# Will this change to a Trainium2 kernel pass its check?

The kernel runs 3 model parts in a row (ast, sdxl, stablelm) on the 8 cores of one Trainium2 chip. It is written with Tile and Bass and kept as a source tree under src/, which a build step joins into one file. The check builds it, runs it in the instruction-level simulator with the race detector on, and compares the outputs with a reference. The source before the change passes.

## The change

~~~diff
--- a/src/ast/layer.py
+++ b/src/ast/layer.py
@@ -35,7 +35,7 @@
             tally.wait(nc.sync, mark)
             more_loads()
         v_bias = lambda u, i=i: p.cols.by_layer("b_v", i, u)[:HEAD]
-        attend(k, p, HEADS, windows=((0, 11)[i], 22, 0), v_bias=v_bias)
+        attend(k, p, HEADS, windows=((0, 8)[i], (22, 19)[i], 0), v_bias=v_bias)
         if i == 0:
             constants()
         if i == 0:
--- a/src/ast/mlp.py
+++ b/src/ast/mlp.py
@@ -63,6 +63,8 @@
         tally.wait(nc.gpsimd, tally.at)
     flat = lambda t: t.rearrange("p c n -> p (c n)")
     ex.send("sum", lambda me, to: [(flat(p.part[:]), flat(p.sums_in[:]))], distances=(1,))
+    if i == 0:
+        k.stream.window(6, (k.dve, k.dve.at), (k.act, k.act.at))
     return marks
 def own(k, p, i, seeds, x, cuts):
     nc, banks = k.nc, k.arena.banks[4:6]
@@ -73,6 +75,7 @@
     k.pe.tick(ins)
     for entry in range(ENTRIES):
         k.stream.release(f"ast{i}_down{entry}")
+    k.norm.again = 2 if cuts else 0
     tally, mark = k.exchange.got("sum")
     tally.wait(nc.tensor, mark)
     for (_, _, at, cols), bank in zip(PIECES, banks):
--- a/src/common/norm.py
+++ b/src/common/norm.py
@@ -9,34 +9,38 @@
         self.xn_free = []
         self.hT_free = []
         self.measured = 0
+        self.again = 0
         self.placed = []
     def start(self, k):
         k.pool.tick(k.nc.gpsimd.memset(self.small[:, 7:8], -0.5))
 def measure(k, src, tally, mark):
     b = k.norm
     tally.wait(k.nc.vector, mark)
-    k.dve.tick(k.nc.vector.bn_stats(b.stats[:, b.measured, :], src))
+    k.dve.tick(k.nc.vector.bn_stats(b.stats[:, b.again + b.measured, :], src))
     b.measured += 1
-def statistics(k, eps, again=0):
+    if b.measured == b.again:
+        k.dve.wait(k.nc.scalar, k.dve.at)
+        b.again_mark = k.act.tick(k.nc.scalar.copy(b.stats[:, : b.again, :], b.stats[:, b.again : 2 * b.again, :]))
+def statistics(k, eps):
     nc, b = k.nc, k.norm
-    V, n = nc.vector, b.measured
+    V, n = nc.vector, b.again + b.measured
     k.dve.wait(V, k.dve.at)
-    if again:
-        k.dve.wait(V, k.dve.tick(V.tensor_copy(b.stats[:, n : n + again, :], b.stats[:, :again, :])))
+    if b.again:
+        k.act.wait(V, b.again_mark)
     mean, var, rs = b.small[:, 0:1], b.small[:, 1:2], b.small[:, 2:3]
-    m = k.dve.tick(V.bn_aggr(b.small[:, 0:2], b.stats[:, : n + again, :].rearrange("p a b -> p (a b)")))
+    m = k.dve.tick(V.bn_aggr(b.small[:, 0:2], b.stats[:, :n, :].rearrange("p a b -> p (a b)")))
     k.dve.wait(V, m)
     k.dve.wait(nc.gpsimd, k.dve.tick(V.tensor_scalar(rs, var, eps, None, ALU.add)))
     k.pool.wait(nc.gpsimd, k.pool.at)
     k.pool.wait(V, k.pool.tick(nc.gpsimd.tensor_tensor(rs, rs, b.small[:, 7:8], op=ALU.pow)))
-    b.measured = 0
+    b.measured = b.again = 0
     return mean, rs
-def layer_norm(k, x, eps, groups, gain, shift, targets=None, out=None, cols=None, again=0, filler=None, grouped=1):
+def layer_norm(k, x, eps, groups, gain, shift, targets=None, out=None, cols=None, filler=None, grouped=1):
     nc, b = k.nc, k.norm
     out = b.hT if out is None else out
     cols = cols or slice(0, OWN)
     targets = targets or (lambda block: [block])
-    mean, rs = statistics(k, eps, again)
+    mean, rs = statistics(k, eps)
     for tally, mark in b.xn_free:
         tally.wait(nc.vector, mark)
     blocks = groups[-1][1]
--- a/src/sdxl/mlp.py
+++ b/src/sdxl/mlp.py
@@ -80,6 +80,7 @@
     k.exchange.send("sums", lambda me, to: moves, distances=(slot,), ends=lambda d: f"sums{d}")
 def collect(k, p, seeds, meanwhile):
     nc, ex = k.nc, k.exchange
+    k.norm.again = 3
     got = {slot: ex.got(f"sums{slot}") for slot in (3, 2, 1)}
     banks = k.arena.banks[0:4]
     for slot in (0, 3, 2, 1):
--- a/src/sdxl/self_attention.py
+++ b/src/sdxl/self_attention.py
@@ -13,7 +13,6 @@
         Y0_BANKS,
         GROUPS,
         targets=lambda b: [b, b + 6] if b < 4 else [b],
-        again=2,
     )
     share(k, p, norm, y0, lambda: k.warm(11, k.arena.banks[1]), buffer=p.hTq)
     memory.send(k, p, far=False)
--- a/src/stablelm/inputs.py
+++ b/src/stablelm/inputs.py
@@ -9,7 +9,7 @@
 def share(k, p, filler):
     nc, ex = k.nc, k.exchange
     odd = slice(1, 96, 2)
-    layer_norm(k, p.y1, EPS, BANKS, None, None, out=p.hT, cols=odd, again=3, filler=filler)
+    layer_norm(k, p.y1, EPS, BANKS, None, None, out=p.hT, cols=odd, filler=filler)
     for tally in (k.dve, k.act):
         tally.wait(nc.gpsimd, tally.at)
     flat = lambda t: t.rearrange("p c n -> p (c n)")
--- a/src/stablelm/layer.py
+++ b/src/stablelm/layer.py
@@ -53,7 +53,6 @@
         fold(k, p, "q", c)
     p.scaled["q"] = [(k.dve, k.dve.at), (k.act, k.act.at)]
     add_biases(k, p, bank)
-    k.warm(1, k.arena.banks[4])
 def project(k, p):
     k.stream.window(17, k.exchange.left("lm_h"))
     for pt in p.PT:
~~~

## Review

The diff moves the duplicated statistics from statistics() into measure() through k.norm.again. This look, from the names in the norm.py hunk, asks which files call measure, statistics and layer_norm, and where norm.stats, measured and again are used across src.

~~~text
$ grep -rnE 'measure\(|measured|statistics\(|layer_norm\(|again|\.stats|import.*norm|Norm\(' src
src/sdxl/self_attention.py:9:    norm = Norm(
src/sdxl/self_attention.py:16:        again=2,
src/sdxl/mlp.py:11:    norm = Norm(
src/sdxl/cross_attention.py:2:from src.common.norm import layer_norm
src/sdxl/cross_attention.py:11:    ready = layer_norm(k, p.x, EPS, NORM_BANKS, g, b, filler=lambda: (memory.turn_keys(k, p, k.arena.banks[4:6]), k.warm(6, k.arena.banks[7])))
src/common/norm.py:5:        self.stats = a.kept("stats", [OWN, 8, 6], F32)
src/common/norm.py:11:        self.measured = 0
src/common/norm.py:15:def measure(k, src, tally, mark):
src/common/norm.py:18:    k.dve.tick(k.nc.vector.bn_stats(b.stats[:, b.measured, :], src))
src/common/norm.py:19:    b.measured += 1
src/common/norm.py:20:def statistics(k, eps, again=0):
src/common/norm.py:22:    V, n = nc.vector, b.measured
src/common/norm.py:24:    if again:
src/common/norm.py:25:        k.dve.wait(V, k.dve.tick(V.tensor_copy(b.stats[:, n : n + again, :], b.stats[:, :again, :])))
src/common/norm.py:27:    m = k.dve.tick(V.bn_aggr(b.small[:, 0:2], b.stats[:, : n + again, :].rearrange("p a b -> p (a b)")))
src/common/norm.py:32:    b.measured = 0
src/common/norm.py:34:def layer_norm(k, x, eps, groups, gain, shift, targets=None, out=None, cols=None, again=0, filler=None, grouped=1):
src/common/norm.py:39:    mean, rs = statistics(k, eps, again)
src/common/mlp.py:2:from src.common.norm import layer_norm
src/common/mlp.py:22:    p.h_ready = layer_norm(k, x, c.eps, c.banks, c.gain, c.shift, out=out, filler=filler, **c.layer_norm)
src/common/residual.py:52:            measure(k, bank.ap[:OWN, a - at : z - at], k.pe, m)
src/common/residual.py:60:            measure(k, x[:, a:z], *p.x_mark)
src/ast/layer.py:15:        measure(k, p.x_in[:, a : a + 384], *loaded)
src/ast/mlp.py:10:    norm = Norm(EPS, lambda c: cols.get(("g_m", i), c), lambda c: cols.get(("b_m", i), c), NORM_BANKS, GROUPS)
src/ast/attention.py:9:    share(k, p, Norm(EPS, g, b, NORM_BANKS, GROUPS, grouped=GROUP), x, filler, buffer=p.hTq)
src/stablelm/inputs.py:4:from src.common.norm import layer_norm
src/stablelm/inputs.py:12:    layer_norm(k, p.y1, EPS, BANKS, None, None, out=p.hT, cols=odd, again=3, filler=filler)
src/stablelm/weights.py:41:    V, again, out = k.nc.vector, chunk(k, name, c + XN_CHUNKS, k.nc.vector), scaled(k, p, name, c)
src/stablelm/weights.py:46:    k.dve.tick(V.scalar_tensor_tensor(out, again, gain(p, c + XN_CHUNKS), out, ALU.mult, ALU.add))
~~~

The grep shows measure called at src/common/residual.py:52 and 60 and src/ast/layer.py:15, and stats allocated at src/common/norm.py:5 with 8 rows. This look at norm.py, the changed file, asks how small, stats and the consumers of mean are laid out and synchronised.

~~~text
$ cat -n src/common/norm.py | sed -n '1,80p'
1	from src.common.dims import ACTF, ALU, BF16, F32, OWN, P
2	class NormBuffers:
3	    def __init__(self, k):
4	        a = k.arena
5	        self.stats = a.kept("stats", [OWN, 8, 6], F32)
6	        self.small = a.kept("small", [OWN, 8], F32)
7	        self.xn = a.kept("xn", [OWN, 1280], BF16)
8	        self.hT = a.kept("hT", [P, 10, OWN], BF16)
9	        self.xn_free = []
10	        self.hT_free = []
11	        self.measured = 0
12	        self.placed = []
13	    def start(self, k):
14	        k.pool.tick(k.nc.gpsimd.memset(self.small[:, 7:8], -0.5))
15	def measure(k, src, tally, mark):
16	    b = k.norm
17	    tally.wait(k.nc.vector, mark)
18	    k.dve.tick(k.nc.vector.bn_stats(b.stats[:, b.measured, :], src))
19	    b.measured += 1
20	def statistics(k, eps, again=0):
21	    nc, b = k.nc, k.norm
22	    V, n = nc.vector, b.measured
23	    k.dve.wait(V, k.dve.at)
24	    if again:
25	        k.dve.wait(V, k.dve.tick(V.tensor_copy(b.stats[:, n : n + again, :], b.stats[:, :again, :])))
26	    mean, var, rs = b.small[:, 0:1], b.small[:, 1:2], b.small[:, 2:3]
27	    m = k.dve.tick(V.bn_aggr(b.small[:, 0:2], b.stats[:, : n + again, :].rearrange("p a b -> p (a b)")))
28	    k.dve.wait(V, m)
29	    k.dve.wait(nc.gpsimd, k.dve.tick(V.tensor_scalar(rs, var, eps, None, ALU.add)))
30	    k.pool.wait(nc.gpsimd, k.pool.at)
31	    k.pool.wait(V, k.pool.tick(nc.gpsimd.tensor_tensor(rs, rs, b.small[:, 7:8], op=ALU.pow)))
32	    b.measured = 0
33	    return mean, rs
34	def layer_norm(k, x, eps, groups, gain, shift, targets=None, out=None, cols=None, again=0, filler=None, grouped=1):
35	    nc, b = k.nc, k.norm
36	    out = b.hT if out is None else out
37	    cols = cols or slice(0, OWN)
38	    targets = targets or (lambda block: [block])
39	    mean, rs = statistics(k, eps, again)
40	    for tally, mark in b.xn_free:
41	        tally.wait(nc.vector, mark)
42	    blocks = groups[-1][1]
43	    half = (blocks + 1) // 2
44	    marks = []
45	    for a, z in ((0, half), (half, blocks)):
46	        part = slice(a * P, z * P)
47	        for at, tally, mark in b.placed:
48	            if at < z * P:
49	                tally.wait(nc.vector, mark)
50	        marks.append(k.dve.tick(nc.vector.tensor_scalar(b.xn[:, part], x[:, part], mean, rs, ALU.subtract, ALU.mult)))
51	    b.placed = []
52	    if filler:
53	        filler()
54	    turned = []
55	    banks = [k.arena.banks[i] for i in (6, 7, 4, 3)]
56	    for (a, z, _), bank in zip(groups, banks):
57	        bank.claim(nc.tensor)
58	        k.dve.wait(nc.tensor, marks[0 if z <= half else 1])
59	        for c in range(a, z):
60	            dst = bank.ap.bitcast(BF16)[:, (c - a) * OWN : (c - a + 1) * OWN]
61	            first = c // grouped * grouped * P
62	            t = nc.tensor.transpose(dst, b.xn[:, first + c % grouped : first + grouped * P : grouped], k.ident[:OWN, :OWN])
63	        turned.append(k.pe.tick(t))
64	    b.xn_free = [(k.pe, k.pe.at)]
65	    ready = []
66	    for n, ((a, z, on_act), bank, mark) in enumerate(zip(groups, banks, turned)):
67	        eng, tally = (nc.scalar, k.act) if on_act else (nc.vector, k.dve)
68	        k.pe.wait(eng, mark)
69	        for t2, m2 in b.hT_free:
70	            t2.wait(eng, m2)
71	        if gain is None:
72	            src = bank.ap.bitcast(BF16)[:, : (z - a) * OWN].rearrange("p (c n) -> p c n", n=OWN)[:, :, cols]
73	            dst = out[:, a:z, :]
74	            tally.tick(nc.scalar.copy(dst, src) if on_act else nc.vector.tensor_copy(dst, src))
75	            ready += [(n, c, tally, tally.at) for c in range(a, z)]
76	            bank.give(tally)
77	            continue
78	        for c in range(a, z):
79	            src = bank.ap.bitcast(BF16)[:, (c - a) * OWN : (c - a + 1) * OWN][:, cols]
80	            for to in targets(c):
~~~

The grep pointed to src/common/residual.py:52 and 60, and src/ast/layer.py:15, as the calls of measure. This look asks in which order and how many pieces are measured for each residual, and how measured can reach the value of again.

~~~text
$ cat -n src/common/residual.py | sed -n '1,70p'
1	from src.common.dims import ALU, F32, OWN
2	from src.common.norm import measure
3	def seed(k, bank, bias, *sources):
4	    nc = k.nc
5	    k.dve.wait(nc.tensor, k.idle_mark)
6	    bank.claim(nc.tensor)
7	    m = k.pe.tick(nc.tensor.matmul(bank.ap[:OWN, : bias.shape[-1]], lhsT=k.ones[: bias.shape[0]], rhs=bias, start=True, stop=True))
8	    k.pe.wait(nc.vector, m)
9	    for at, x in sources:
10	        out = bank.ap[:OWN, at : at + x.shape[-1]]
11	        k.dve.tick(nc.vector.tensor_tensor(out, out, x, op=ALU.add))
12	    return k.dve.at
13	def accumulate(k, bank, cols, terms):
14	    for lhsT, rhs in terms:
15	        ins = k.nc.tensor.matmul(bank.ap[:OWN, :cols], lhsT=lhsT, rhs=rhs, start=False, stop=True, skip_group_check=True)
16	    return ins
17	def project(k, p, layer, lhs, pieces, banks, seeds, phases, meanwhile=None, ready={}):
18	    nc = k.nc
19	    def part(piece, bank, these):
20	        entry, col, _, cols = piece
21	        w = k.stream.use(f"{layer}{entry}")
22	        def terms():
23	            for c in these:
24	                if c in ready:
25	                    ready[c][0].wait(nc.tensor, ready[c][1])
26	                yield lhs[:, c, :], w[:, c, col : col + cols]
27	        return accumulate(k, bank, cols, terms())
28	    for n, (these, arrival) in enumerate(phases):
29	        last = n == len(phases) - 1
30	        if last and meanwhile:
31	            meanwhile()
32	        if arrival:
33	            arrival[0].wait(nc.tensor, arrival[1])
34	        if last:
35	            break
36	        for piece, bank, mark in zip(pieces, banks, seeds):
37	            k.dve.wait(nc.tensor, mark)
38	            part(piece, bank, these)
39	    for n, (piece, bank, mark) in enumerate(zip(pieces, banks, seeds)):
40	        entry, _, at, cols = piece
41	        k.dve.wait(nc.tensor, mark)
42	        m = k.pe.tick(part(piece, bank, these))
43	        if n + 1 == len(pieces) or pieces[n + 1][0] != entry:
44	            k.stream.release(f"{layer}{entry}", m)
45	        settle(k, p, p.x, bank, at, cols)
46	def settle(k, p, x, bank, at, cols, cuts=()):
47	    nc, m = k.nc, k.pe.at
48	    edges = [at] + [c for c in cuts if at < c < at + cols] + [at + cols]
49	    rounded = x.dtype != F32
50	    if not rounded:
51	        for a, z in zip(edges, edges[1:]):
52	            measure(k, bank.ap[:OWN, a - at : z - at], k.pe, m)
53	        k.dve.wait(nc.scalar, k.dve.at)
54	    k.pe.wait(nc.scalar, m)
55	    p.x_mark = k.act, k.act.tick(nc.scalar.copy(x[:, at : at + cols], bank.ap[:OWN, :cols]))
56	    bank.give(k.act)
57	    k.norm.placed.append((at, *p.x_mark))
58	    if rounded:
59	        for a, z in zip(edges, edges[1:]):
60	            measure(k, x[:, a:z], *p.x_mark)
~~~

The norm.py hunk shows that the copy on scalar writes rows 0 to again-1, reads rows again to 2*again-1, and fires after exactly again measurements. From the sdxl/mlp.py hunk: does collect measure three pieces after setting again, and in which order?

~~~text
$ cat -n src/sdxl/mlp.py | sed -n '1,80p'
1	from src.common.dims import OWN, P
2	from src.common.heads import token_runs
3	from src.common.mlp import Mlp, Norm, hid_ready, hidden, seeds, share
4	from src.common.residual import accumulate, settle
5	from src.sdxl.config import CHUNKS, EPS, HEADS, NORM_BANKS, OWN_BLOCKS, PIECES
6	EARLY = (29, 28, 27, 26)
7	ORDER = (2, 1, 0)
8	SEEDS = {10: (0, 1), 11: (2,), 12: (3,)}
9	def mlp(k, p, after_share, steps, meanwhile):
10	    cols = p.cols
11	    norm = Norm(
12	        EPS,
13	        lambda c: cols.get("g_m", c),
14	        lambda c: cols.get("b_m", c),
15	        NORM_BANKS,
16	        (((0,), None), ((1,), "pair"), ((2, 3), "die")),
17	        lands_on=("k0", "k", "v", *HEADS.arrivals(), "memory", "past"),
18	    )
19	    c = Mlp(
20	        "sdxl",
21	        CHUNKS,
22	        OWN_BLOCKS,
23	        gated=True,
24	        bias=lambda name, m: cols.get(f"b_{name}", m),
25	        wide=("sdxl_b_down", p.wide_of("b_down")),
26	        norm=norm,
27	        entry=lambda name, m, j: (f"sdxl_{name}{m // 5}", j, m % 5),
28	        done=lambda name, m: [f"sdxl_{name}{m // 5}"] if m % 5 == 4 else [],
29	        windows={"die": 34, 25: 25},
30	    )
31	    tally, mark = p.got["past"]
32	    tally.wait(k.nc.gpsimd, mark)
33	    k.stream.ahead = 4
34	    share(k, p, norm, p.x, lambda: k.warm(9, k.arena.banks[5]))
35	    after_share()
36	    early, rest = map(list, steps)
37	    hidden(k, p, c, {unit: lambda n=n: take(early, n) for n, unit in enumerate(EARLY)})
38	    k.stream.ahead = 5
39	    k.stream.window(17, (k.pe, k.pe.at))
40	    marks = partial(k, p, rest, lambda n: seeds(k, p, c, PIECES[n : n + 1], k.arena.banks[n : n + 1]))
41	    collect(k, p, marks, meanwhile)
42	def take(work, left):
43	    count = -(-len(work) // (left + 1))
44	    for step in work[:count]:
45	        step()
46	    del work[:count]
47	def partial(k, p, steps, seeds):
48	    nc, banks = k.nc, k.arena.banks
49	    n, marks, p.part_marks = 0, [], {}
50	    for tb in ORDER:
51	        for _, _, at, cols in PIECES:
52	            bank = banks[n % 6]
53	            bank.claim(nc.tensor)
54	            for m in range(OWN_BLOCKS):
55	                hid_ready(k, p, m)
56	                w = k.stream.use(f"sdxl_down{m // 5}")
57	                lhsT = p.hid[:, m, tb * P : (tb + 1) * P]
58	                ins = nc.tensor.matmul(bank.ap[:, :cols], lhsT=lhsT, rhs=w[:, m % 5, at : at + cols], start=m == 0, stop=m == OWN_BLOCKS - 1)
59	            eng, tally = ((nc.vector, k.dve), (nc.scalar, k.act))[n % 2]
60	            k.pe.wait(eng, k.pe.tick(ins))
61	            dst, src = p.part[:, tb, at : at + cols], bank.ap[:, :cols]
62	            tally.tick(nc.vector.tensor_copy(dst, src) if tally is k.dve else nc.scalar.copy(dst, src))
63	            bank.give(tally)
64	            p.part_marks[tb, at] = tally, tally.at
65	            n += 1
66	            for piece in SEEDS.get(n, ()):
67	                marks += seeds(piece)
68	            take(steps, max(0, 9 - n))
69	        for slot in (3, 2, 1):
70	            if OWN * slot // P == tb:
71	                for tally in (k.dve, k.act):
72	                    tally.wait(nc.gpsimd, tally.at)
73	                send_slot(k, p, slot)
74	    for i in range(2):
75	        k.stream.release(f"sdxl_down{i}")
76	    return marks
77	def send_slot(k, p, slot):
78	    runs = token_runs(0, at=OWN * slot)
79	    moves = [(p.part[q : q + n, chunk, :], p.sums_in[row : row + n, slot, :]) for row, n, chunk, q in runs]
80	    k.exchange.send("sums", lambda me, to: moves, distances=(slot,), ends=lambda d: f"sums{d}")
~~~

own in src/ast/mlp.py also sets again. This look asks which pieces own settles after the assignment, with which cuts, and what stands around the window.

~~~text
$ cat -n src/ast/mlp.py | sed -n '1,80p'
1	from src.ast.config import CHUNKS, DOWN, EPS, NORM_BANKS, OWN_BLOCKS, PIECES, UP
2	from src.common.dims import OWN, P
3	from src.common.mlp import Mlp, Norm, hid_ready, hidden, seeds, share
4	from src.common.residual import accumulate, settle
5	SDXL_WRAP = 512
6	GROUPS = (((0,), None), ((1,), "pair"))
7	ENTRIES = OWN_BLOCKS // DOWN
8	def mlp(k, p, i, last, filler, after_share=None, between={}):
9	    cols = p.cols
10	    norm = Norm(EPS, lambda c: cols.get(("g_m", i), c), lambda c: cols.get(("b_m", i), c), NORM_BANKS, GROUPS)
11	    c = Mlp(
12	        f"ast{i}",
13	        CHUNKS,
14	        OWN_BLOCKS,
15	        gated=False,
16	        bias=lambda name, m: cols.get(("b_up", i), m),
17	        wide=(f"b_down{i}", p.wide_of("b_down", i)),
18	        norm=norm,
19	        entry=lambda name, m, j: (f"ast{i}_up{j // UP}", j % UP, m),
20	        done=lambda name, m: [f"ast{i}_up{n}" for n in range(CHUNKS // UP) if m == OWN_BLOCKS - 1],
21	        windows={},
22	    )
23	    share(k, p, norm, p.x, filler)
24	    k.stream.window((30, 29)[i], *k.norm.xn_free)
25	    if after_share:
26	        after_share()
27	    hidden(k, p, c, between)
28	    marks = sibling(k, p, i, lambda: seeds(k, p, c, PIECES, k.arena.banks[4:6]))
29	    own(k, p, i, marks, p.y0 if last else p.x, cuts=(SDXL_WRAP,) if last else ())
30	def terms(k, p, i, slot, at, cols, entry):
31	    for n in range(DOWN):
32	        m = DOWN * entry + n
33	        hid_ready(k, p, m)
34	        yield p.hid[:, m, slot * OWN : (slot + 1) * OWN], k.stream.use(f"ast{i}_down{entry}")[:, n, at : at + cols]
35	def sibling(k, p, i, seeds):
36	    nc, ex, banks = k.nc, k.exchange, k.arena.banks[0:2]
37	    engines = ((nc.vector, k.dve), (nc.scalar, k.act))
38	    for bank, (eng, _) in zip(banks, engines):
39	        ex.sent("sum").wait(eng, ex.sent("sum").at)
40	        bank.claim(nc.tensor)
41	    for entry in range(ENTRIES):
42	        for half, bank in enumerate(banks):
43	            for j in range(CHUNKS // 2):
44	                col = (CHUNKS // 2 * half + j) * P
45	                out = bank.ap[:, j * OWN : (j + 1) * OWN]
46	                for n in range(DOWN):
47	                    m = DOWN * entry + n
48	                    hid_ready(k, p, m)
49	                    w = k.stream.use(f"ast{i}_down{entry}")[:, n, col : col + P]
50	                    ins = nc.tensor.matmul(
51	                        out, lhsT=w, rhs=p.hid[:, m, OWN : 2 * OWN], start=(entry, j, n) == (0, 0, 0), stop=m == OWN_BLOCKS - 1, skip_group_check=True
52	                    )
53	            if (entry, half) == (0, 1):
54	                marks = seeds()
55	            if entry == ENTRIES - 1:
56	                eng, tally = engines[half]
57	                k.pe.wait(eng, k.pe.tick(ins))
58	                dst = p.part[:, CHUNKS // 2 * half : CHUNKS // 2 * (half + 1), :].rearrange("p c n -> p (c n)")
59	                src = bank.ap[:, : CHUNKS // 2 * OWN]
60	                tally.tick(nc.vector.tensor_copy(dst, src) if eng is nc.vector else nc.scalar.copy(dst, src))
61	                bank.give(tally)
62	    for _, tally in engines:
63	        tally.wait(nc.gpsimd, tally.at)
64	    flat = lambda t: t.rearrange("p c n -> p (c n)")
65	    ex.send("sum", lambda me, to: [(flat(p.part[:]), flat(p.sums_in[:]))], distances=(1,))
66	    return marks
67	def own(k, p, i, seeds, x, cuts):
68	    nc, banks = k.nc, k.arena.banks[4:6]
69	    for (_, _, at, cols), bank, mark in zip(PIECES, banks, seeds):
70	        k.dve.wait(nc.tensor, mark)
71	        for entry in range(ENTRIES):
72	            ins = accumulate(k, bank, cols, terms(k, p, i, 0, at, cols, entry))
73	    k.pe.tick(ins)
74	    for entry in range(ENTRIES):
75	        k.stream.release(f"ast{i}_down{entry}")
76	    tally, mark = k.exchange.got("sum")
77	    tally.wait(nc.tensor, mark)
78	    for (_, _, at, cols), bank in zip(PIECES, banks):
79	        for c in range(at // P, (at + cols) // P):
80	            out = bank.ap[:OWN, c * P - at : (c + 1) * P - at]
~~~

The diff edits attend windows, adds k.stream.window in src/ast/mlp.py and removes a k.warm in src/stablelm/layer.py. This look asks where window and its kin are defined and called, and where warm is defined, in all of src.

~~~text
$ grep -rnE 'window|def warm|idle_mark|def use|def release|Stream\(|stream\.add|stream\.start' src
src/sdxl/self_attention.py:36:    k.stream.window(52, p.almost)
src/sdxl/layer.py:12:    attend(k, p, HEADS, windows=(13, 26, 13), after_v=after_v, gelu=False)
src/sdxl/mlp.py:29:        windows={"die": 34, 25: 25},
src/sdxl/mlp.py:39:    k.stream.window(17, (k.pe, k.pe.at))
src/sdxl/cross_attention.py:124:    k.stream.window(52)
src/schedule.py:30:        k.stream.add(stream_order(k, a, s, q))
src/schedule.py:32:        k.stream.window(9)
src/schedule.py:40:        def warm(n=8):
src/schedule.py:65:    print("loads outside the windows:", k.stream.late)
src/common/core.py:19:        self.stream = Stream(self)
src/common/core.py:26:        self.idle_mark = self.dve.at
src/common/core.py:27:    def warm(self, n, bank, cols=512):
src/common/core.py:31:        self.dve.wait(nc.tensor, self.idle_mark)
src/common/stream.py:35:    def use(self, name, eng=None):
src/common/stream.py:44:    def use_chunk(self, name, c):
src/common/stream.py:49:    def release(self, name, mark=None):
src/common/stream.py:51:    def window(self, kilobytes, *after):
src/common/mlp.py:9:    def __init__(self, layer, chunks, blocks, gated, bias, wide, norm, entry, done, windows):
src/common/mlp.py:11:        self.bias, self.wide, self.groups, self.norm, self.entry, self.done, self.windows = bias, wide, norm.groups, norm, entry, done, windows
src/common/mlp.py:64:        if c.windows.get(got):
src/common/mlp.py:65:            k.stream.window(c.windows[got], k.exchange.left(got))
src/common/mlp.py:71:            if unit in c.windows:
src/common/mlp.py:72:                k.stream.window(c.windows[unit], (k.pe, k.pe.at))
src/common/exchange.py:65:        k.dve.wait(self.nc.gpsimd, k.idle_mark)
src/common/attend.py:5:def attend(k, p, heads, windows, after_v=None, gelu=True, v_bias=None):
src/common/attend.py:9:    k.stream.window(windows[0], *p.k_marks)
src/common/attend.py:12:        k.stream.window(windows[1], *p.v_marks)
src/common/attend.py:22:            k.stream.window(windows[2], (k.pe, k.pe.at + 8))
src/common/residual.py:5:    k.dve.wait(nc.tensor, k.idle_mark)
src/ast/layer.py:38:        attend(k, p, HEADS, windows=((0, 11)[i], 22, 0), v_bias=v_bias)
src/ast/mlp.py:21:        windows={},
src/ast/mlp.py:24:    k.stream.window((30, 29)[i], *k.norm.xn_free)
src/ast/plan.py:86:        k.dve.wait(nc.scalar, k.idle_mark)
src/ast/attention.py:20:    k.stream.window((13, 15)[i], (k.pe, k.pe.at))
src/stablelm/layer.py:58:    k.stream.window(17, k.exchange.left("lm_h"))
~~~

The lines so far show only the head of collect, in the diff: the listing of src/sdxl/mlp.py stops at send_slot, so the order of measurement is open. In ast, own loops over PIECES with SDXL_WRAP 512 as the cut when last. From collect in the diff, this look asks what it settles, in which order, and with how many pieces.

~~~text
$ cat -n src/sdxl/mlp.py | sed -n '81,110p'
81	def collect(k, p, seeds, meanwhile):
82	    nc, ex = k.nc, k.exchange
83	    got = {slot: ex.got(f"sums{slot}") for slot in (3, 2, 1)}
84	    banks = k.arena.banks[0:4]
85	    for slot in (0, 3, 2, 1):
86	        if slot == 2:
87	            meanwhile()
88	        if slot:
89	            tally, mark = got[slot]
90	            tally.wait(nc.tensor, mark)
91	        for (_, _, at, cols), bank, mark in zip(PIECES, banks, seeds):
92	            part = slice(at, at + cols)
93	            if not slot:
94	                tally, evacuated = p.part_marks[0, at]
95	                tally.wait(nc.tensor, evacuated)
96	                k.dve.wait(nc.tensor, mark)
97	            ins = accumulate(k, bank, cols, [(k.ident[:OWN, :OWN], p.sums_in[:, slot, part] if slot else p.part[:OWN, 0, part])])
98	            if slot == 1:
99	                k.pe.tick(ins)
100	                settle(k, p, p.y1, bank, at, cols, cuts=(768,))
~~~

The grep gave src/common/stream.py:51 as the definition of window, which the diff calls with 6 kilobytes and with 8 and 19 in place of 11 and 22. This look asks how window chooses and gates the loads, and what a later use waits for.

~~~text
$ cat -n src/common/stream.py | sed -n '1,80p'
1	from src.common.arena import RING
2	from src.common.dims import P
3	from src.common.tally import Tally
4	STEP = 3200
5	AHEAD = 7
6	class Entry:
7	    def __init__(self, name, chunks, *sources):
8	        self.name, self.chunks, self.sources, cols = name, chunks, [], 0
9	        for src in sources:
10	            self.sources.append((cols, src.shape[-1], src))
11	            cols += src.shape[-1]
12	        self.cols = cols
13	        self.bytes = 2 * chunks * cols
14	        self.offset = self.ap = None
15	        self.ahead = []
16	        self.steps = []
17	        self.marks = []
18	        self.freed = None
19	class Side:
20	    def __init__(self, name, emit, size):
21	        self.name, self.emit, self.bytes = name, emit, size
22	class Stream:
23	    def __init__(self, k):
24	        self.k, self.nc, self.eng = k, k.nc, k.nc.sync
25	        self.sems = [Tally(k.tc, f"load{i}") for i in range(2 * AHEAD)]
26	        self.queue, self.resident, self.by_name, self.late = [], [], {}, []
27	        self.head = 0
28	        self.steps = []
29	        self.ahead = 3
30	    def add(self, items):
31	        self.queue += items
32	        for e in items:
33	            assert e.name not in self.by_name, e.name
34	            self.by_name[e.name] = e
35	    def use(self, name, eng=None):
36	        e = self.by_name[name]
37	        while e.ap is None or e.ahead:
38	            self.late.append(self.queue[0].name)
39	            assert self._open(), f"{name}: the ring is too small for this order"
40	            self._next()
41	        for tally, mark in e.marks:
42	            tally.wait(eng or self.nc.tensor, mark)
43	        return e.ap
44	    def use_chunk(self, name, c):
45	        e = self.by_name[name]
46	        end, tally, mark = next(s for s in e.steps if s[0] > c)
47	        tally.wait(self.nc.tensor, mark)
48	        return e.ap[:, c, :]
49	    def release(self, name, mark=None):
50	        self.by_name[name].freed = self.k.pe.at if mark is None else mark
51	    def window(self, kilobytes, *after):
52	        left = 1024 * kilobytes
53	        while self.queue and self._open():
54	            e = self.queue[0]
55	            size = e.bytes if isinstance(e, Side) else e.bytes // e.chunks * (e.ahead[0].stop - e.ahead[0].start)
56	            if size > left:
57	                return
58	            for tally, mark in after:
59	                tally.wait(self.eng, mark)
60	            self._next()
61	            left -= size
62	    def _open(self):
63	        e = self.queue[0]
64	        if isinstance(e, Side) or e.ap is not None:
65	            return True
66	        at = self.head if self.head + e.bytes <= RING else 0
67	        over = [r for r in self.resident if r.offset < at + e.bytes and r.offset + r.bytes > at]
68	        if any(r.freed is None for r in over):
69	            return False
70	        e.over = [r.freed for r in over]
71	        self.resident = [r for r in self.resident if r not in over] + [e]
72	        e.offset = at
73	        flat = self.k.arena.ring[:, at // 2 : at // 2 + e.bytes // 2]
74	        e.ap = flat.rearrange("p (c m) -> p c m", c=e.chunks)
75	        step = min([max(1, STEP // (2 * e.cols)), *(src.group for _, _, src in e.sources if isinstance(src, Grouped))])
76	        e.ahead = [slice(c, min(c + step, e.chunks)) for c in range(0, e.chunks, step)]
77	        self.head = at + e.bytes
78	        return True
79	    def _next(self):
80	        e = self.queue[0]
~~~

The listings import PIECES and NORM_BANKS from config; in settle, PIECES and the cuts decide how many statistics rows are measured. This look asks for their values, and for every settle call in src that can feed measure.

~~~text
$ grep -rnE '^ *(PIECES|GROUPS|NORM_BANKS|BANKS|Y0_BANKS|CHUNKS|DOWN|OWN_BLOCKS|OWN|WRAP) = |settle\(|[^a-z_]project\(|collect\(|own\(|x_mark|y1|y0' src
src/sdxl/self_attention.py:6:WRAP = 768
src/sdxl/self_attention.py:7:def qkv(k, p, y0):
src/sdxl/self_attention.py:18:    share(k, p, norm, y0, lambda: k.warm(11, k.arena.banks[1]), buffer=p.hTq)
src/sdxl/self_attention.py:22:def out(k, p, y0):
src/sdxl/self_attention.py:26:    tally, mark = p.x_mark
src/sdxl/self_attention.py:31:                yield a - at, y0[:, a % WRAP : a % WRAP + z - a]
src/sdxl/self_attention.py:37:    ex.sent("y0").wait(nc.scalar, ex.sent("y0").at)
src/sdxl/self_attention.py:38:    project(k, p, "sdxl_o", p.mix_in, PIECES, banks, seeds, HEADS.phases(p.got))
src/sdxl/config.py:3:CHUNKS = 10
src/sdxl/config.py:4:OWN_BLOCKS = 10
src/sdxl/config.py:8:NORM_BANKS = ((0, 3, False), (3, 5, True), (5, 8, False), (8, 10, True))
src/sdxl/config.py:9:Y0_BANKS = ((0, 2, False), (2, 3, True), (3, 4, False), (4, 6, True))
src/sdxl/config.py:12:BANKS = ((0, 1, 2, 3, 6), (4, 5, 4), (0, 1, 2))
src/sdxl/config.py:14:PIECES = tuple((str(i // 2), 320 * (i % 2), 320 * i, 320) for i in range(4))
src/sdxl/layer.py:8:def attention(k, p, y0, x_mark, zeros, gather):
src/sdxl/layer.py:9:    p.x_mark, p.zeros = x_mark, zeros
src/sdxl/layer.py:10:    qkv(k, p, y0)
src/sdxl/layer.py:13:def rest(k, p, y0, after_share, steps, meanwhile):
src/sdxl/layer.py:16:    out(k, p, y0)
src/sdxl/layer.py:19:def gather(k, p, y1_all):
src/sdxl/layer.py:20:    tally, mark = p.x_mark
src/sdxl/layer.py:22:    k.exchange.send("y1", lambda me, to: [(p.y1[:, :], y1_all[me * OWN : (me + 1) * OWN, :])] if to == 0 else [])
src/sdxl/layer.py:23:    k.exchange.got("y1")
src/sdxl/mlp.py:41:    collect(k, p, marks, meanwhile)
src/sdxl/mlp.py:81:def collect(k, p, seeds, meanwhile):
src/sdxl/mlp.py:100:                settle(k, p, p.y1, bank, at, cols, cuts=(768,))
src/sdxl/plan.py:32:        self.y1 = a.kept("x", [OWN, WIDTH], BF16, tag="sdxl_y1")
src/sdxl/memory.py:39:        m = own(k, p, f"sdxl_{key}", bank.ap[:, n * OWN_KV : (n + 1) * OWN_KV])
src/sdxl/memory.py:44:def own(k, p, name, out):
src/sdxl/cross_attention.py:6:GROUPS = ((0, 4), (4, 4), (8, 2))
src/sdxl/cross_attention.py:156:    project(k, p, "sdxl_co", p.mix_in, PIECES, banks, seeds, phases, meanwhile=last, ready=p.turned)
src/schedule.py:20:    y0_all = nc.dram_tensor("y0_all", [TOKENS, 768], BF16)
src/schedule.py:21:    y1_all = nc.dram_tensor("y1_all", [TOKENS, 1280], BF16)
src/schedule.py:27:        hand_over(k, y0_all, "y0", ranks=(0,))
src/schedule.py:28:        hand_over(k, y1_all, "y1", ranks=(0,))
src/schedule.py:29:    with section(k, "first", apart=(y0_all, y1_all), late=late):
src/schedule.py:51:        sdxl.attention(k, s, a.y0, a.x_mark, a.zeros, lambda: ast.gather(k, a, y0_all))
src/schedule.py:52:        sdxl.rest(k, s, a.y0, lambda: lm.clear(k, q), lm.in_mlp(k, q), lambda: lm.early_biases(k, q))
src/schedule.py:54:        sdxl.gather(k, s, y1_all)
src/schedule.py:55:        lm.project(k, q)
(84 lines in all)
~~~

Collect measures 320, 320, 128, 192 and 320 columns, so its first three rows cover columns 0 to 767 and 3 plus 5 fills the 8 rows. window takes Side entries too; it stops when _open refuses or the next piece exceeds the kilobytes left, and makes sync wait for the marks in after before each load. How does _next pick semaphores and queues, and what does it wait for?

~~~text
$ cat -n src/common/stream.py | sed -n '79,130p'
79	    def _next(self):
80	        e = self.queue[0]
81	        if isinstance(e, Side):
82	            self.queue.pop(0)
83	            e.emit()
84	            return
85	        for freed in e.over:
86	            self.k.pe.wait(self.eng, freed)
87	        part = e.ahead.pop(0)
88	        self._step([(e.ap[p, c, at : at + n], ap) for at, n, src in e.sources for p, c, ap in parts(src, part)])
89	        e.steps.append((part.stop, *self.steps[-1]))
90	        e.marks = [s[1:] for s in e.steps[-AHEAD:]]
91	        if not e.ahead:
92	            self.queue.pop(0)
93	    def _step(self, moves):
94	        if len(self.steps) >= self.ahead:
95	            tally, mark = self.steps[-self.ahead]
96	            tally.wait(self.eng, mark)
97	        tally = self.sems[len(self.steps) % len(self.sems)]
98	        for out, in_ in moves:
99	            tally.tick(self.eng.dma_start(out=out, in_=in_), 16)
100	        self.steps.append((tally, tally.at))
101	class Grouped:
102	    def __init__(self, w, group):
103	        self.w = w.rearrange("(g p c) m -> p g c m", p=P, c=group)
104	        self.group, self.shape = group, (P, w.shape[0] // P, w.shape[-1])
105	    def parts(self, chunks):
106	        g, first = divmod(chunks.start, self.group)
107	        return [(slice(0, P), chunks, self.w[:, g, first : first + chunks.stop - chunks.start])]
108	def parts(src, chunks):
109	    return src.parts(chunks) if hasattr(src, "parts") else [(slice(0, P), chunks, src[:, chunks])]
110	def rows(w, first, chunks, col=0, cols=None):
111	    cols = w.shape[-1] if cols is None else cols
112	    return w[first * P : (first + chunks) * P, col : col + cols].rearrange("(c p) m -> p c m", p=P)
~~~

The window lines treat Side entries as opened with no ring check, so whether a Side load stays behind its guard when the windows change is open. This look asks where Side entries and Entry names are built, and where ahead is set.

~~~text
$ grep -rnE 'Side\(|Entry\(|Grouped\(|\.ahead = |def stream_order|RING =|more_loads|nc\.sync|k\.again|loads outside|^UP =|^DOWN =|^PIECES =|^OWN_BLOCKS =|^CHUNKS =' src
src/sdxl/self_attention.py:35:    k.stream.ahead = 5
src/sdxl/config.py:3:CHUNKS = 10
src/sdxl/config.py:4:OWN_BLOCKS = 10
src/sdxl/config.py:14:PIECES = tuple((str(i // 2), 320 * (i % 2), 320 * i, 320) for i in range(4))
src/sdxl/mlp.py:33:    k.stream.ahead = 4
src/sdxl/mlp.py:38:    k.stream.ahead = 5
src/sdxl/plan.py:12:    return [Entry(f"sdxl_{key}{i}", CHUNKS, rows(w, 0, CHUNKS, 640 * i, 640)) for i in range(2)]
src/sdxl/plan.py:14:    return [Entry(f"sdxl_{key}", MEM_CHUNKS, Grouped(k.ins[f"sdxl_w_{key}"], MEM_CHUNKS)) for key in ("ck", "cv")]
src/sdxl/plan.py:17:    out = [Entry("sdxl_kq", CHUNKS, *k_q_v[:2]), Entry("sdxl_v", CHUNKS, k_q_v[2])]
src/sdxl/plan.py:18:    out += [Entry(f"sdxl_o{i}", CHUNKS, HeadRows(k.ins["sdxl_w_o"], HEADS, 640 * i, 640)) for i in range(2)]
src/sdxl/plan.py:23:            out.append(Entry(f"sdxl_{key}{i}", CHUNKS, rows(k.ins[f"sdxl_w_{key}"], 0, CHUNKS, 640 * i, 640)))
src/sdxl/plan.py:24:    out += [Entry(f"sdxl_down{i}", 5, rows(k.ins["sdxl_w_down"], 5 * i, 5)) for i in range(2)]
src/sdxl/plan.py:66:            Side("mem", lambda: k.side("mem", self.mem[:], k.ins["sdxl_mem"][:, :]), 4096),
src/sdxl/plan.py:77:            k.dve.wait(nc.sync, k.dve.at)
src/schedule.py:31:        k.stream.ahead = 5
src/schedule.py:45:        def more_loads():
src/schedule.py:46:            s.cols.load(nc.sync)
src/schedule.py:47:            q.cols.load(nc.sync)
src/schedule.py:48:            q.load_angles(k, nc.sync)
src/schedule.py:50:        ast.run(k, a, warm, constants, more_loads, stages, s)
src/schedule.py:64:        store(tc, out, rows, nc.sync if t < 2 else nc.scalar)
src/schedule.py:65:    print("loads outside the windows:", k.stream.late)
src/schedule.py:66:def stream_order(k, a, s, q):
src/schedule.py:72:            (queue or tc.nc.sync).dma_start(out=out, in_=src)
src/common/arena.py:3:RING = 91 * 1024
src/common/core.py:38:        self.loads[name].tick((queue or self.nc.sync).dma_start(out=out, in_=in_), 16)
src/common/stream.py:15:        self.ahead = []
src/common/stream.py:24:        self.k, self.nc, self.eng = k, k.nc, k.nc.sync
src/common/stream.py:29:        self.ahead = 3
src/common/stream.py:76:        e.ahead = [slice(c, min(c + step, e.chunks)) for c in range(0, e.chunks, step)]
src/common/attend.py:8:    k.stream.ahead = 4
src/common/attend.py:11:        k.stream.ahead = 6
src/ast/config.py:4:CHUNKS = 6
src/ast/config.py:5:OWN_BLOCKS = 12
src/ast/config.py:6:DOWN = 6
src/ast/config.py:7:UP = 3
src/ast/config.py:8:PIECES = (("", 0, 0, 384), ("", 384, 384, 384))
src/ast/layer.py:9:def run(k, p, warm, constants, more_loads, stages, sdxl):
src/ast/layer.py:35:            tally.wait(nc.sync, mark)
src/ast/layer.py:36:            more_loads()
(52 lines in all)
~~~

The last result put a Side named mem at src/sdxl/plan.py:66 and a sync wait at line 77; _next emits a Side without a ring wait, and _step waits for the step self.ahead back. Is the tile that mem writes shared with an ast tile, and which wait guards it if the new 6 kilobyte window runs it sooner?

~~~text
$ cat -n src/sdxl/plan.py | sed -n '8,84p'
8	COLUMN_KEYS = ("g_a", "b_a", "g_c", "b_c", "g_m", "b_m", "b_gate", "b_up")
9	WIDE_KEYS = ("b_o", "b_co", "b_down")
10	def halves(k, key):
11	    w = k.ins[f"sdxl_w_{key}"]
12	    return [Entry(f"sdxl_{key}{i}", CHUNKS, rows(w, 0, CHUNKS, 640 * i, 640)) for i in range(2)]
13	def memory_weights(k):
14	    return [Entry(f"sdxl_{key}", MEM_CHUNKS, Grouped(k.ins[f"sdxl_w_{key}"], MEM_CHUNKS)) for key in ("ck", "cv")]
15	def weights(k):
16	    k_q_v = [rows(k.ins[f"sdxl_w_{key}"], 0, CHUNKS) for key in "kqv"]
17	    out = [Entry("sdxl_kq", CHUNKS, *k_q_v[:2]), Entry("sdxl_v", CHUNKS, k_q_v[2])]
18	    out += [Entry(f"sdxl_o{i}", CHUNKS, HeadRows(k.ins["sdxl_w_o"], HEADS, 640 * i, 640)) for i in range(2)]
19	    for key in ("cq", "co"):
20	        out += halves(k, key)
21	    for i in range(2):
22	        for key in ("gate", "up"):
23	            out.append(Entry(f"sdxl_{key}{i}", CHUNKS, rows(k.ins[f"sdxl_w_{key}"], 0, CHUNKS, 640 * i, 640)))
24	    out += [Entry(f"sdxl_down{i}", 5, rows(k.ins["sdxl_w_down"], 5 * i, 5)) for i in range(2)]
25	    return out
26	class Plan:
27	    def __init__(self, k, ast):
28	        a = k.arena
29	        self.got = ast.got
30	        self.cols = self.columns(k)
31	        self.x = a.kept("x", [OWN, WIDTH], F32, tag="sdxl_x")
32	        self.y1 = a.kept("x", [OWN, WIDTH], BF16, tag="sdxl_y1")
33	        self.wide = a.kept("wide", [P, len(WIDE_KEYS) - 1, WIDTH], BF16, tag="sdxl_wide")
34	        self.b_down = a.kept("b_down", [1, WIDTH], BF16)
35	        self.hTq, self.h_pair_read = a.shared("sdxl_hTq", [P, DIE, CHUNKS, OWN], BF16), None
36	        self.h_flat = a.shared("h_flat", [P, CHUNKS, UNIT], BF16, tag="sdxl_h_flat")
37	        self.Q, self.K, self.V, self.PT, self.mixn, self.mix_in = ast.Q, ast.K, ast.V, ast.PT, ast.mixn, ast.mix_in
38	        self.maxima = ast.maxima
39	        self.mixT = a.shared("mixT", [P, 3 * UNIT], BF16, tag="sdxl_mixT")
40	        self.mem = a.shared("mem", [MEM, MEM_CHUNKS * P], BF16)
41	        self.memT = a.kept("memT", [P, MEM_CHUNKS, MEM], BF16)
42	        self.kv_own = a.kept("kvc", [MEM, 2 * OWN_KV], BF16, tag="kv_own")
43	        self.KV = a.shared("KV", [MEM, CORES, 2 * OWN_KV], BF16)
44	        self.keys = a.shared("keys", [MEM, WIDTH], BF16)
45	        self.KTc = a.shared("KTc", [P, CHUNKS, MEM], BF16)
46	        self.Vc = a.shared("Vc", [MEM, 2 * CHUNKS, HEAD + 2], BF16)
47	        self.onehot = a.kept("onehot", [P, 4, P], BF16)
48	        self.q2 = a.shared("q2", [P, CHUNKS, 2, OWN], BF16)
49	        self.nmc = a.kept("nmc", [OWN, 2 * CHUNKS], BF16)
50	        self.nmcT = a.kept("nmcT", [P, 3, 2 * OWN], BF16)
51	        self.PTc = a.shared("PTc", [P, 2 * CHUNKS, OWN], BF16)
52	        self.mix_tok = a.shared("mix_tok", [OWN, 2 * CHUNKS, HEAD], BF16)
53	        self.rec = a.kept("stats", [OWN, 2 * CHUNKS], F32, tag="sdxl_rec")
54	        self.hT_all = a.shared("hT_all", [P, 4, CHUNKS, OWN], BF16)
55	        self.acts = [Slot(a.shared(f"act{i}", [P, UNIT], BF16)[:]) for i in range(2)]
56	        self.hid = a.shared("hid", [P, OWN_BLOCKS, 4 * OWN], BF16)
57	        self.part = a.shared("sdxl_part", [P, 3, WIDTH], BF16)
58	        self.sums_in = a.shared("sums_in", [OWN, 4, WIDTH], BF16)
59	    def wide_of(self, key):
60	        return self.b_down[:] if key == "b_down" else self.wide[:, WIDE_KEYS.index(key), :]
61	    def columns(self, k):
62	        parts = [(key, k.ins[f"sdxl_{key}"][:]) for key in COLUMN_KEYS]
63	        return Columns(k, "sdxl", KEPT + KEPT_PLAN["cols"][0] + 480, parts, SHARED + SHARED_PLAN["scratch"][0] + 512)
64	    def memory_items(self, k):
65	        return [
66	            Side("mem", lambda: k.side("mem", self.mem[:], k.ins["sdxl_mem"][:, :]), 4096),
67	            *memory_weights(k),
68	        ]
69	    def load_wide(self, k, keys):
70	        nc = k.nc
71	        if "b_o" in keys:
72	            k.pe.wait(nc.gpsimd, k.pe.at)
73	            k.pool.wait(nc.gpsimd, k.pool.at)
74	            k.pool.wait(nc.gpsimd, k.pool.tick(nc.gpsimd.memset(self.wide[:], 0.0)))
75	            queue = nc.gpsimd
76	        else:
77	            k.dve.wait(nc.sync, k.dve.at)
78	            queue = None
79	        for key in keys:
80	            k.side(f"sdxl_{key}", self.wide_of(key)[0:1], k.ins[f"sdxl_{key}"][:].rearrange("(o n) -> o n", o=1), queue)
~~~

plan.py:40 shows mem as a shared tile, but those lines did not show its neighbours or k.side, so that point stays open. plan.py:53 places sdxl_rec on the stats bytes (20 F32, 80 bytes, rows 0 to 3). Does the changed kernel pass the check?

## Verdict

1. The change copies the repeated statistics on scalar inside measure, places them first, cuts two attend windows of the second ast layer by 3 KB each, and adds one window of 6 KB in the first layer's mlp.
2. Before, vector wrote, copied and aggregated stats in order (norm.py:18-27). Now scalar waits for the vector count after the bn_stats, hence also after an earlier bn_aggr; statistics waits for again_mark. Later bn_stats of the same norm write rows from 2*again on, so none of them overlaps the copy.
3. Rows: collect settles 320-column pieces with cut 768 (sdxl/mlp.py:100, residual.py:48): 320, 320, 128, 192, 320. Three rows cover 768 columns; 3+5=8 fills norm.py:5. ast pieces of 384 (config.py:8) with cut 512 give 384, 128, 256; two rows cover 512. own's settle call itself was not read.
4. Deadlock: scalar's copy waits for a bn_stats whose mark x_mark was issued earlier on scalar (residual.py:55-60), so likely no cycle.
5. sdxl_rec shares the stats bytes (sdxl/plan.py:53). Its accesses were not read; likely finished before collect. This point stays open, with low weight.
6. Loads: _open refuses a place whose holder is not released, _next waits for released marks (stream.py:68, 85), and use opens late loads. _step waits for the step self.ahead back, at most 6 in the values read, under 14 semaphores. The guard of Side loads such as mem stays open; this weighs most, yet the window total of 6-3-3=0 limits the shift.
7. The removed warm call's effects were not read in full; open, low weight. Likely passes.

Forecast: passes.

## The check

~~~text
tile_stack_ast_sdxl_stablelm.py: 37 modules, 2802 lines
Relative error of output 0 in the simulator: 3.935e-03
Relative error of output 1 in the simulator: 4.762e-03
Relative error of output 2 in the simulator: 5.056e-03
1 passed
~~~

## What the pass rests on

The check passed, which leaves open what the safety rests on. Two waits stand out in the diff: scalar on vector in measure, and vector on again_mark in statistics. The end of own was unread before. How does it settle, and does a later vector wait on scalar cover again_mark there?

~~~text
$ cat -n src/ast/mlp.py | sed -n '67,100p'
67	        k.stream.window(6, (k.dve, k.dve.at), (k.act, k.act.at))
68	    return marks
69	def own(k, p, i, seeds, x, cuts):
70	    nc, banks = k.nc, k.arena.banks[4:6]
71	    for (_, _, at, cols), bank, mark in zip(PIECES, banks, seeds):
72	        k.dve.wait(nc.tensor, mark)
73	        for entry in range(ENTRIES):
74	            ins = accumulate(k, bank, cols, terms(k, p, i, 0, at, cols, entry))
75	    k.pe.tick(ins)
76	    for entry in range(ENTRIES):
77	        k.stream.release(f"ast{i}_down{entry}")
78	    k.norm.again = 2 if cuts else 0
79	    tally, mark = k.exchange.got("sum")
80	    tally.wait(nc.tensor, mark)
81	    for (_, _, at, cols), bank in zip(PIECES, banks):
82	        for c in range(at // P, (at + cols) // P):
83	            out = bank.ap[:OWN, c * P - at : (c + 1) * P - at]
84	            ins = nc.tensor.matmul(out, lhsT=p.sums_in[:, c, :], rhs=k.ident[:], start=False, stop=True, skip_group_check=True)
85	        k.pe.tick(ins)
86	        settle(k, p, x, bank, at, cols, cuts)
~~~

The self-attention norm consumes the ast statistics with again equal to 2. This look at the file of that hunk asks which instructions stand between own and statistics, and whether they make vector wait for a later scalar mark.

~~~text
$ cat -n src/sdxl/self_attention.py | sed -n '1,24p'
1	from src.common.mlp import Norm, share
2	from src.common.qkv import GROUPS, Split, kqv
3	from src.common.residual import project, seed
4	from src.sdxl import memory
5	from src.sdxl.config import BANKS, CHUNKS, EPS, HEADS, PIECES, START, Y0_BANKS
6	WRAP = 768
7	def qkv(k, p, y0):
8	    cols = p.cols
9	    norm = Norm(
10	        EPS,
11	        lambda c: cols.get("g_a", c),
12	        lambda c: cols.get("b_a", c),
13	        Y0_BANKS,
14	        GROUPS,
15	        targets=lambda b: [b, b + 6] if b < 4 else [b],
16	    )
17	    share(k, p, norm, y0, lambda: k.warm(11, k.arena.banks[1]), buffer=p.hTq)
18	    memory.send(k, p, far=False)
19	    k.warm(1, k.arena.banks[5])
20	    kqv(k, p, Split("sdxl", HEADS, CHUNKS, BANKS, START, q_on_act=(4,)))
21	def out(k, p, y0):
22	    nc, ex = k.nc, k.exchange
23	    bias, banks = p.wide_of("b_o"), k.arena.banks[0:4]
24	    k.loaded("sdxl_b_o", nc.tensor)
~~~

share in common/mlp.py is called by qkv in src/sdxl/self_attention.py per the earlier grep, and calls layer_norm at line 22. This look asks whether share puts any wait on vector before that call.

~~~text
$ cat -n src/common/mlp.py | sed -n '1,45p'
1	from src.common.dims import ACTF, ALU, OWN, P
2	from src.common.norm import layer_norm
3	from src.common.residual import seed
4	class Norm:
5	    def __init__(self, eps, gain, shift, banks, groups, lands_on=(), **layer_norm):
6	        self.eps, self.gain, self.shift, self.banks = eps, gain, shift, banks
7	        self.groups, self.lands_on, self.layer_norm = groups, lands_on, layer_norm
8	class Mlp:
9	    def __init__(self, layer, chunks, blocks, gated, bias, wide, norm, entry, done, windows):
10	        self.layer, self.chunks, self.blocks, self.gated = layer, chunks, blocks, gated
11	        self.bias, self.wide, self.groups, self.norm, self.entry, self.done, self.windows = bias, wide, norm.groups, norm, entry, done, windows
12	        self.width = chunks * P
13	def share(k, p, c, x, filler=None, buffer=None):
14	    nc, ex = k.nc, k.exchange
15	    buffer = p.hT_all if buffer is None else buffer
16	    out = buffer[:, 0]
17	    for eng in (nc.vector, nc.scalar):
18	        for _, name in c.groups[1:]:
19	            ex.sent(name).wait(eng, ex.sent(name).at)
20	        if p.h_pair_read:
21	            p.h_pair_read[0].wait(eng, p.h_pair_read[1])
22	    p.h_ready = layer_norm(k, x, c.eps, c.banks, c.gain, c.shift, out=out, filler=filler, **c.layer_norm)
23	    for tally in (k.dve, k.act):
24	        tally.wait(nc.gpsimd, tally.at)
25	    if c.lands_on:
26	        ex.drain(*c.lands_on)
27	    src = out.rearrange("p c n -> p (c n)")
28	    to_slot = lambda me, to: [(src, buffer[:, me ^ to].rearrange("p c n -> p (c n)"))]
29	    for slots, name in c.groups[1:]:
30	        for slot in slots:
31	            ex.send(name, to_slot, distances=(slot,))
32	    for _, name in c.groups[1:]:
33	        p.got[name] = ex.got(name)
34	def seeds(k, p, c, pieces, banks):
35	    k.loaded(c.wide[0], k.nc.tensor)
36	    tally, mark = p.x_mark
37	    tally.wait(k.nc.vector, mark)
38	    return [seed(k, bank, c.wide[1][:, at : at + n], (0, p.x[:, at : at + n])) for (_, _, at, n), bank in zip(pieces, banks)]
39	def weights(k, c, name, m, j):
40	    entry, chunk, block = c.entry(name, m, j)
41	    return k.stream.use(entry)[:, chunk, block * P : (block + 1) * P]
42	def hidden(k, p, c, between={}):
43	    nc, banks = k.nc, k.arena.banks
44	    unit, p.hid_marks = 0, {}
45	    names = ("gate", "up") if c.gated else ("up",)
~~~

The grep over src placed the hand-over from ast to sdxl at src/schedule.py:50 and 51, with constants and more_loads passed to ast. This look asks whether anything between them adds a vector wait on scalar.

~~~text
$ cat -n src/schedule.py | sed -n '26,66p'
26	    def late():
27	        hand_over(k, y0_all, "y0", ranks=(0,))
28	        hand_over(k, y1_all, "y1", ranks=(0,))
29	    with section(k, "first", apart=(y0_all, y1_all), late=late):
30	        k.stream.add(stream_order(k, a, s, q))
31	        k.stream.ahead = 5
32	        k.stream.window(9)
33	        a.early.load(nc.scalar)
34	        nc.scalar.preload_act_table(ACTF.Exp)
35	        a.cols.load(nc.scalar)
36	        k.start_warm()
37	        identity(k)
38	        k.norm.start(k)
39	        a.got["past"] = k.exchange.past()
40	        def warm(n=8):
41	            k.warm(n, k.arena.banks[2])
42	        def constants():
43	            q.load_table(k)
44	            memory.constants(k, s)
45	        def more_loads():
46	            s.cols.load(nc.sync)
47	            q.cols.load(nc.sync)
48	            q.load_angles(k, nc.sync)
49	        stages = [lambda: s.cols.turn(k.arena.banks[6]), *lm_plan.constants(k, q, *k.arena.banks[6:8])]
50	        ast.run(k, a, warm, constants, more_loads, stages, s)
51	        sdxl.attention(k, s, a.y0, a.x_mark, a.zeros, lambda: ast.gather(k, a, y0_all))
52	        sdxl.rest(k, s, a.y0, lambda: lm.clear(k, q), lm.in_mlp(k, q), lambda: lm.early_biases(k, q))
53	        lm.norm(k, q)
54	        sdxl.gather(k, s, y1_all)
55	        lm.project(k, q)
56	    store(tc, outs[1][:, :], y1_all[:TOKENS, :])
57	    store(tc, outs[0][:, :], y0_all[:TOKENS, :])
58	    with section(k, "lm", apart=q.rows):
59	        lm.attend(k, q)
60	        for t, _, _ in rows_out:
61	            hand_over(k, q.rows[t], f"lm_y{t}", ranks=(0,), eng=nc.tensor if t < 2 else nc.vector)
62	        k.exchange.drain()
63	    for t, rows, out in rows_out:
64	        store(tc, out, rows, nc.sync if t < 2 else nc.scalar)
65	    print("loads outside the windows:", k.stream.late)
66	def stream_order(k, a, s, q):
~~~

The lines of own show it settling two pieces with cuts, so the copy follows the 128-column row and one 256-column row comes after it. In share, vector waits for ex.sent marks, and no x_mark wait was seen before statistics. Is the wait on again_mark what orders bn_aggr after the scalar copy?

The wait of vector on b.again_mark in statistics orders bn_aggr after the scalar copy that writes stats rows 0 to again-1. In ast the copy comes after the last x_mark, so no wait on x_mark covers it, and the last bn_stats runs beside it. Without the wait, vector's bn_aggr for the first sdxl norm reads rows 0 and 1 while scalar may be writing them. The kernel should fail with the race detector's report on stats, likely scalar's write against vector's read.

~~~diff
--- a/src/common/norm.py
+++ b/src/common/norm.py
@@ -26,7 +26,7 @@
     V, n = nc.vector, b.again + b.measured
     k.dve.wait(V, k.dve.at)
     if b.again:
-        k.act.wait(V, b.again_mark)
+        pass
     mean, var, rs = b.small[:, 0:1], b.small[:, 1:2], b.small[:, 2:3]
     m = k.dve.tick(V.bn_aggr(b.small[:, 0:2], b.stats[:, :n, :].rearrange("p a b -> p (a b)")))
     k.dve.wait(V, m)
~~~

Data race: the build should succeed and the run should stop with RaceCondition on the stats tile, likely between the scalar copy of the repeated rows and vector's bn_aggr in the first sdxl norm.

~~~text
tile_stack_ast_sdxl_stablelm.py: 37 modules, 2802 lines
E   concourse.bass_interp.WorkerRaceCondition: Worker process crashed during simulation: 3 (exit code 1)
E   Worker 3 raised bass_rust.RaceCondition: Single-core race (core 2)
E   READ(timed_kernel/stats_99) without proper synchronization with prior op WRITE(timed_kernel/stats_99) which is Activation instruction #150, but this READ is only synchronized with Activation instructions through #149.
E   Prior Instruction I-10708 : ACT TensorCopy wait:S[dve_done]>=141 out=[dt.float32@timed_kernel/stats_99_set:[[48, 96], [1, 12]]] in=[dt.float32@timed_kernel/stats_99_set+12:[[48, 96], [1, 12]]]  update:S[act_done]++1 layer=timed_kernel
E   Current Instruction I-10717 : DVE BNStatsAggregate wait:S[dve_done]>=142 out=[dt.float32@timed_kernel/small_100_set:[[8, 96], [1, 2]]] in=[dt.float32@timed_kernel/stats_99_set:[[48, 96], [1, 30]]]  update:S[dve_done]++1 layer=timed_kernel
E   Prior WRITE AP: PhysicalAccessPattern(ap=[[48, 96], [1, 12]], offset=0, dtype=dt.float32, dynamic_ap_info=None, memref='timed_kernel/stats_99', memsetref='timed_kernel/stats_99_set', shape_register=None, bass_ap=None)
E   Current READ AP: PhysicalAccessPattern(ap=[[48, 96], [1, 30]], offset=0, dtype=dt.float32, dynamic_ap_info=None, memref='timed_kernel/stats_99', memsetref='timed_kernel/stats_99_set', shape_register=None, bass_ap=None)
E   Shadow view of prior WRITE:25
E   Shadow view of current READ:1168
E   Prior Instruction Traceback:
E     File "test_sim_stack_ast_sdxl_stablelm.py", line 1161, in test_tile_stack_ast_sdxl_stablelm
E       _rtest()
E     File "test_sim_stack_ast_sdxl_stablelm.py", line 867, in test_tile_stack_ast_sdxl_stablelm
E       _ret = tile_stack_ast_sdxl_stablelm_kernel(tc, ins, outs)
E     File "src/main.py:36, in tile_stack_ast_sdxl_stablelm_kernel
E       schedule__run(tc, ins, outs)
E     File "src/schedule.py:50, in schedule__run
E       ast_layer__run(k, a, warm, constants, more_loads, stages, s)
E     File "src/ast/layer.py:48, in ast_layer__run
E       ast_mlp__mlp(k, p, i, True, warm, between={ast_config__OWN_BLOCKS - 1: lambda: [stage() for stage in stages[3:]]})
E     File "src/ast/mlp.py:29, in ast_mlp__mlp
E       ast_mlp__own(k, p, i, marks, p.y0 if last else p.x, cuts=(ast_mlp__SDXL_WRAP,) if last else ())
E     File "src/ast/mlp.py:86, in ast_mlp__own
E       common_residual__settle(k, p, x, bank, at, cols, cuts)
E     File "src/common/residual.py:60, in common_residual__settle
E       common_norm__measure(k, x[:, a:z], *p.x_mark)
E     File "src/common/norm.py:23, in common_norm__measure
E       b.again_mark = k.act.tick(k.nc.scalar.copy(b.stats[:, : b.again, :], b.stats[:, b.again : 2 * b.again, :]))
E   Current Instruction Traceback:
E     File "test_sim_stack_ast_sdxl_stablelm.py", line 1161, in test_tile_stack_ast_sdxl_stablelm
E       _rtest()
E     File "test_sim_stack_ast_sdxl_stablelm.py", line 867, in test_tile_stack_ast_sdxl_stablelm
E       _ret = tile_stack_ast_sdxl_stablelm_kernel(tc, ins, outs)
E     File "src/main.py:36, in tile_stack_ast_sdxl_stablelm_kernel
E       schedule__run(tc, ins, outs)
E     File "src/schedule.py:51, in schedule__run
E       sdxl_layer__attention(k, s, a.y0, a.x_mark, a.zeros, lambda: ast_layer__gather(k, a, y0_all))
E     File "src/sdxl/layer.py:10, in sdxl_layer__attention
E       sdxl_self_attention__qkv(k, p, y0)
E     File "src/sdxl/self_attention.py:17, in sdxl_self_attention__qkv
...
E       mean, rs = common_norm__statistics(k, eps)
E     File "src/common/norm.py:31, in common_norm__statistics
E       m = k.dve.tick(V.bn_aggr(b.small[:, 0:2], b.stats[:, :n, :].rearrange("p a b -> p (a b)")))
E   caused by RuntimeError: in instruction I-10717: OpDebugInfo(OpDebugInfoData { op_name: None, tensorizer_id: None, filename: Some("tile_stack_ast_sdxl_stablelm.py"), lineno: Some(529), bass_funcname: Some("common_norm__statistics"), kernel_name: Some("test_tile_stack_ast_sdxl_stablelm:timed_kernel"), 
1 failed
~~~

## Why

In src/common/norm.py, measure lets scalar copy the repeated rows of stats once vector's bn_stats is counted, and statistics makes vector wait for again_mark before bn_aggr reads them. With that second wait removed, the run stopped with RaceCondition on stats: bn_aggr in the first sdxl norm read what Activation instruction #150, the copy, had written, but was synchronized only through #149. The copy's own wait on vector, the copy made in collect, the changed load windows and the removed warm call were not isolated; the changed kernel passed with all of them together.

In the version before the change and in the one that passed, vector waited for the mark of the copy of the repeated stats rows before bn_aggr read them; the version without that wait raced.

Read before the verdict: src/common/norm.py:1-80, src/common/residual.py:1-70, src/sdxl/mlp.py:1-80, src/ast/mlp.py:1-80, src/sdxl/mlp.py:81-110, src/common/stream.py:1-80, src/common/stream.py:79-130, src/sdxl/plan.py:8-84.
